# Will this change to a Trainium2 kernel pass its check?

The kernel runs 3 model parts in a row (switch, bloom560, glmedge) on the 8 cores of one Trainium2 chip. It is written with Tile and Bass and kept as a source tree under src/, which a build step joins into one file. The check builds it, runs it in the instruction-level simulator with the race detector on, and compares the outputs with a reference. The source before the change passes.

## The change

~~~diff
--- a/src/common/stream.py
+++ b/src/common/stream.py
@@ -1,8 +1,10 @@
 from dataclasses import dataclass
+from math import prod
 from typing import Callable
 from src.common.kinds import P
 from src.common.order import after
 RING = 4
+AHEAD = 3 * 2 ** 18
 @dataclass
 class Load:
     slot: str
@@ -25,7 +27,10 @@
         sem = self.sems[self.turn % RING]
         self.turn += 1
         with self.env.tc.tile_critical(name="loads", done={(sem, 16 * len(dmas)): tiles}) as section:
-            for dst, src in dmas:
+            for i, (dst, src) in enumerate(dmas):
+                ahead = max(2, AHEAD // (prod(src.shape) * 2))
+                if i >= ahead:
+                    getattr(self.env.nc, queue).wait_ge(sem, 16 * (i - ahead + 1))
                 getattr(self.env.nc, queue).dma_start(out=dst, in_=src).then_inc(sem, 16)
         if behind is not None:
             after(self.env, section, behind)
--- a/src/schedule.py
+++ b/src/schedule.py
@@ -111,7 +111,7 @@
     bl_inputs.spread_bias(env, b)
     bl_qkv.clear_queries(env, b)
     bl_qkv.also(env, b, lambda link: sw_combine.home(env, t, link))
-    keep_warm(env, 14)
+    keep_warm(env, 12)
     env.enter("bl.qkv")
     rest_of_v = bl_qkv.project(env, b)
     env.enter("bl.attn")
~~~

## Review

The change adds a wait on the load semaphore inside the loop of src/common/stream.py and lowers a keep_warm argument in src/schedule.py. How are the semaphores, the ring of turns and the critical section set up in src/common/stream.py?

~~~text
$ cat -n src/common/stream.py | sed -n '1,80p'
1	from dataclasses import dataclass
2	from typing import Callable
3	from src.common.kinds import P
4	from src.common.order import after
5	RING = 4
6	@dataclass
7	class Load:
8	    slot: str
9	    window: str
10	    source: Callable
11	    part: tuple = (0, None)
12	    base: int = 0
13	def matrix(name, tile=None):
14	    def source(env):
15	        w = env.ins[name]
16	        w = w[:, :] if tile is None else w[tile, :, :]
17	        return w.rearrange("(k p) c -> p k c", p=P)
18	    return source
19	class Stream:
20	    def __init__(self, env, loads):
21	        self.env, self.loads, self.tiles, self.turn = env, loads, {}, 0
22	        self.sems = [env.tc.alloc_semaphore(f"stream{i}") for i in range(RING)]
23	        self.small = []
24	    def group(self, tiles, dmas, behind=None, queue="sync"):
25	        sem = self.sems[self.turn % RING]
26	        self.turn += 1
27	        with self.env.tc.tile_critical(name="loads", done={(sem, 16 * len(dmas)): tiles}) as section:
28	            for dst, src in dmas:
29	                getattr(self.env.nc, queue).dma_start(out=dst, in_=src).then_inc(sem, 16)
30	        if behind is not None:
31	            after(self.env, section, behind)
32	    def later(self, tile, dmas):
33	        self.small.append((tile, dmas))
34	    def small_loads(self):
35	        dmas, sem = [dma for _, dmas in self.small for dma in dmas], self.env.tc.alloc_semaphore("small")
36	        with self.env.tc.tile_critical(name="small", done={(sem, 16 * len(dmas)): [tile for tile, _ in self.small]}):
37	            for dst, src in dmas:
38	                self.env.nc.gpsimd.dma_start(out=dst, in_=src).then_inc(sem, 16)
39	    def open(self, window, behind=None):
40	        for load in self.loads:
41	            if load.window == window:
42	                self.group([self.tile(load.slot)], self.dmas(load), behind)
43	    def tile(self, slot):
44	        if slot not in self.tiles:
45	            self.tiles[slot] = self.env.sb(slot)
46	        return self.tiles[slot]
47	    def dmas(self, load):
48	        src, dst, (first, last) = load.source(self.env), self.tile(load.slot), load.part
49	        return [(dst[:, k - load.base, :], src[:, k, :]) for k in range(first, last or src.shape[1])]
50	    def early(self, slot, window):
51	        for load in self.loads:
52	            if (load.slot, load.window) == (slot, window):
53	                for dst, src in self.dmas(load):
54	                    self.env.nc.sync.dma_start(out=dst, in_=src)
55	    def __getitem__(self, slot):
56	        return self.tiles[slot]
~~~

Stream.group takes one of RING = 4 semaphores by turn, and every DMA adds 16 to it with done at 16 * len(dmas). Hazards so far: an intermediate wait that increments of several DMAs in flight can meet, stale counts on a reused semaphore, and a sync queue blocked by the new wait. The printed part of src/common/stream.py does not show how many DMAs a group gets or which queue each caller names, and the number, with the sizes, decides whether the new wait is reached, the queue which engine waits. Which lines in src call group, open, early or small_loads, and which pass a queue?

~~~text
$ grep -rnE '\.group\(|\.open\(|\.early\(|small_loads|queue=|Stream\(' src
src/bloom/inputs.py:30:    env.w.group([tail] + [b["w" + n] for n in "qkv"], dmas)
src/bloom/inputs.py:33:    env.w.group([b["wo"][0]], [(b["wo"][0][:, n, :], rows(env.ins["bloom560_w_o"], env.half * (4 * P * D) + n * P * D, [[D, P], [1, D]]))
src/bloom/inputs.py:37:    env.w.group([b["rows"]], [(b["rows"][0:1, i, :], rows(env.ins[f"bloom560_b_{name}"], 0, [[D, 1], [1, D]]))
src/bloom/mlp.py:48:            env.w.open("bl.hot", made)
src/bloom/mlp.py:81:    env.w.open("gl.hidden", env.arrived(env.g["all"][:, 512:1024]))
src/bloom/qkv.py:20:    env.w.open("bl.qkv", env.note())
src/switch/inputs.py:23:        env.w.group([raw], [(raw[:], env.ins["switch_w_" + name][:, :].rearrange("(p k) c -> p k c", p=P))], behind)
src/switch/inputs.py:35:    env.w.group([mine], [dma for i in range(2) for dma in (
src/switch/inputs.py:38:    env.w.group([t["own"]], own_rows(env, "switch_x", D, t["own"]))
src/switch/inputs.py:44:    env.w.group([t["gates"], t["gown"], t["gm_row"]], [
src/switch/combine.py:17:        env.w.early("sw_down", "experts")
src/schedule.py:58:    env.w.open("start")
src/schedule.py:67:    env.w.small_loads()
src/schedule.py:78:    env.w.open("sw.proj", env.note())
src/schedule.py:91:    env.w.open("experts", env.note())
src/schedule.py:94:    env.w.open("experts, late")
src/schedule.py:97:    env.w.open("gather", env.note())
src/schedule.py:123:    env.w.open("bl.proj", env.note())
src/common/stream.py:24:    def group(self, tiles, dmas, behind=None, queue="sync"):
src/common/stream.py:34:    def small_loads(self):
src/common/stream.py:42:                self.group([self.tile(load.slot)], self.dmas(load), behind)
src/common/env.py:12:        self.w = Stream(self, loads)
src/common/attention.py:40:                self.env.w.open(f"{self.layer}.attn", mm)
~~~

The listing shows no caller naming a queue. It left open how docs treat a wait between several DMAs that raise one semaphore. Which pages and lines in docs speak of DMA increments, partial waits or completion order?

~~~text
$ grep -rnE 'semaphore race|out of order|in order|then_inc|SemaphoreRace|partial' docs
(library or docs, not printed)
~~~

The docs grep pointed to docs/trainium-docs/programming-models/02-tile.md lines 129 to 143 and 326, which name critical sections. What do lines 105 to 180 of that page say about waits inside a body and the semaphore in done?

~~~text
$ cat -n docs/trainium-docs/programming-models/02-tile.md | sed -n '105,183p'
(library or docs, not printed)
~~~

The docs grep also pointed to docs/trainium-docs/engines/05-dma-engines.md line 145 onward, on the reason for sixteen increments, which bears on whether a wait between DMAs can be met by different increments. What do lines 125 to 156 say of partial counts and order within a queue?

~~~text
$ cat -n docs/trainium-docs/engines/05-dma-engines.md | sed -n '125,156p'
(library or docs, not printed)
~~~

The page 02-tile.md states listed counts start at section entry, this core's increments of a listed semaphore wait for the earlier section's full count, and body order stays with the kernel; 05-dma-engines.md warns that with two DMAs in flight on one semaphore the later one can fill a partial count. The source of each Load, which sets the number of DMAs and their shape, was not in the printed lines of src/common/stream.py. Where in src are Load and matrix entries built, with which parts and windows?

~~~text
$ grep -rnE 'Load\(|matrix\(' src
src/bloom/inputs.py:6:    Load("bl_up", "experts, late", matrix("bloom560_w_up"), (0, 7)),
src/bloom/inputs.py:7:    Load("bl_up", "gather", matrix("bloom560_w_up"), (7, 8)),
src/bloom/inputs.py:8:    Load("bl_down", "bl.qkv", matrix("bloom560_w_down"), (0, 12)),
src/bloom/inputs.py:9:    Load("bl_down", "bl.hot", matrix("bloom560_w_down"), (12, 16)),
src/switch/inputs.py:6:    Load("sw_gate", "start", matrix("switch_w_gate", 0)),
src/switch/inputs.py:7:    Load("sw_up", "start", matrix("switch_w_up", 0)),
src/switch/inputs.py:8:    Load("sw_down", "start", matrix("switch_w_down", 0), (0, 4)),
src/switch/inputs.py:9:    Load("sw_down", "sw.proj", matrix("switch_w_down", 0), (4, 8)),
src/switch/inputs.py:10:    Load("sw_down", "experts", matrix("switch_w_down", 0), (8, 12)),
src/common/stream.py:13:def matrix(name, tile=None):
src/glm/inputs.py:3:    Load("gl_gate", "bl.qkv", matrix("glmedge_w_gate")),
src/glm/inputs.py:4:    Load("gl_up", "bl.proj", matrix("glmedge_w_up"), (0, 12)),
src/glm/inputs.py:5:    Load("gl_up", "bl.hot", matrix("glmedge_w_up"), (12, 16)),
src/glm/inputs.py:6:    Load("gl_down", "bl.hot", matrix("glmedge_w_down"), (0, 4)),
src/glm/inputs.py:7:    Load("gl_down_late", "gl.hidden", matrix("glmedge_w_down"), (4, 6), base=4),
~~~

The loads in src/switch/inputs.py, src/bloom/inputs.py and src/glm/inputs.py reach several pieces per group, except bl_up in window gather (7, 8). Which other lines in src wait on or raise a semaphore by hand, and does any wait sit between DMAs on one semaphore?

~~~text
$ grep -rnE 'wait_ge|then_inc|alloc_semaphore|tile_critical' src
src/common/pipe.py:28:        instruction.then_inc(sem, 1)
src/common/pipe.py:33:                self.engine(engine).wait_ge(*mark)
src/common/pipe.py:40:                env.nc.tensor.wait_ge(env.pipe_sem(("step", place, engine, self.set)), before + i + 1)
src/common/pipe.py:46:        with self.env.tc.tile_critical(name=self.name, done=done):
src/common/pipe.py:65:                    self.env.nc.tensor.wait_ge(*ends[i - len(self.banks)])
src/common/stream.py:22:        self.sems = [env.tc.alloc_semaphore(f"stream{i}") for i in range(RING)]
src/common/stream.py:27:        with self.env.tc.tile_critical(name="loads", done={(sem, 16 * len(dmas)): tiles}) as section:
src/common/stream.py:29:                getattr(self.env.nc, queue).dma_start(out=dst, in_=src).then_inc(sem, 16)
src/common/stream.py:35:        dmas, sem = [dma for _, dmas in self.small for dma in dmas], self.env.tc.alloc_semaphore("small")
src/common/stream.py:36:        with self.env.tc.tile_critical(name="small", done={(sem, 16 * len(dmas)): [tile for tile, _ in self.small]}):
src/common/stream.py:38:                self.env.nc.gpsimd.dma_start(out=dst, in_=src).then_inc(sem, 16)
src/common/env.py:24:            self.pipe_sems[key] = self.tc.alloc_semaphore("_".join(str(x) for x in key))
~~~

The grep over src shows stream semaphores raised in line 29 of src/common/stream.py, with the hand waits in src/common/pipe.py on other semaphores. The Load lists show groups with up to twelve named parts but not their column widths. What are the dimensions in the config files of src?

~~~text
$ grep -rnE '^[A-Z_, ]+ = |env\.sb\(.sw_raw|"(sw_gate|sw_up|sw_down|gl_gate|gl_up|gl_down|bl_up|bl_down)"' src
src/main.py:3:ALL = ("core_a", "core_b", "hbm")
src/main.py:4:PAIR = ("core_a", "core_b")
src/bloom/config.py:1:TOKENS = 1024
src/bloom/config.py:2:D = 1024
src/bloom/config.py:3:KD = D // 128
src/bloom/config.py:4:NEW = 768
src/bloom/config.py:5:KQ = NEW // 128
src/bloom/config.py:6:TAIL = (D - NEW) // KQ
src/bloom/config.py:7:F = 4096
src/bloom/config.py:8:FH = F // 2
src/bloom/config.py:9:KF = FH // 128
src/bloom/config.py:10:EPS = 1e-5
src/bloom/config.py:11:SPAN = 1024
src/bloom/config.py:12:MASKED = -1.0e30
src/bloom/output.py:5:PARTS = {"odd": (1, slice(0, HALF), slice(0, 1024))} | {n: (0, slice(HALF, P), cols) for n, cols in enumerate(COLS)}
src/bloom/inputs.py:5:BL_LOADS = [
src/bloom/inputs.py:6:    Load("bl_up", "experts, late", matrix("bloom560_w_up"), (0, 7)),
src/bloom/inputs.py:7:    Load("bl_up", "gather", matrix("bloom560_w_up"), (7, 8)),
src/bloom/inputs.py:8:    Load("bl_down", "bl.qkv", matrix("bloom560_w_down"), (0, 12)),
src/bloom/inputs.py:9:    Load("bl_down", "bl.hot", matrix("bloom560_w_down"), (12, 16)),
src/bloom/mlp.py:7:AHEAD = 7
src/bloom/mlp.py:8:HALF = P // 2
src/bloom/mlp.py:12:    accumulate(env, bank[:], ((env.w["bl_up"][:, k, f * P:(f + 1) * P], tokens(k)) for k in range(KD)))
src/bloom/mlp.py:20:COLS = (slice(0, 512), slice(512, 1024))
src/bloom/mlp.py:21:ENDS = (slice(512, 768), slice(768, 1024))
src/bloom/mlp.py:27:    accumulate(env, bank, ((b["hid"][:, f, cols], env.w["bl_down"][:, f, part]) for f in range(KF)))
src/bloom/project.py:12:PIECES = (slice(0, 512), slice(512, 768), slice(768, 1024))
src/bloom/plan.py:3:BL_SLOTS = [
src/bloom/plan.py:12:    Slot("bl_up", (KD, FH), "sw.proj", "bl.cold"),
src/bloom/plan.py:13:    Slot("bl_down", (KF, D), "bl.norm", "bl.last"),
src/bloom/attend.py:5:ORDER = (7, 6, 5, 4, 3, 2, 1, 0)
src/bloom/qkv.py:5:PARTS = ((0, 2), (2, 4), (4, 6))
src/switch/experts.py:6:COLS = EXPERTS * SLOTS
src/switch/experts.py:7:HALF = SLOTS // STACK
src/switch/experts.py:19:RING = ["mid", "low", "mid", "low"]
src/switch/experts.py:25:            for i, w in enumerate((env.w["sw_gate"], env.w["sw_up"])):
src/switch/experts.py:42:            pairs = [(t["hid"][:, f, j * P:(j + 1) * P], env.w["sw_down"][:, f, part]) for f in range(KF)]
src/switch/config.py:1:TOKENS = 1024
src/switch/config.py:2:TILES = TOKENS // 128
src/switch/config.py:3:D = 768
(117 lines in all)
~~~

In src/bloom/inputs.py bl_down takes twelve parts in window bl.qkv with D = 1024 in src/bloom/config.py, so the added wait is reached; page 05-dma-engines.md line 152 warns but states no detector rule. In src/schedule.py line 114 keeps warm with 14, which becomes 12. Where is keep_warm defined, and does its count enter any ring, bank or semaphore?

~~~text
$ grep -rnE 'keep_warm|def after|def note|def arrived|stream[0-9]|\.sems' src
src/bloom/norm.py:3:from src.common.linear import evacuate, keep_warm
src/bloom/norm.py:32:    keep_warm(env, 6, "wide")
src/bloom/project.py:6:from src.common.linear import keep_warm
src/bloom/project.py:32:    keep_warm(env, 6, "wide")
src/bloom/project.py:34:    keep_warm(env, 2, "wide")
src/switch/qkv.py:3:from src.common.linear import accumulate, evacuate, keep_warm
src/switch/qkv.py:23:    keep_warm(env, 12, "half")
src/switch/qkv.py:31:    keep_warm(env, 2, "half")
src/switch/qkv.py:37:    keep_warm(env, 6, "half")
src/schedule.py:10:from src.common.linear import keep_warm, spread
src/schedule.py:79:    keep_warm(env, 3, "low")
src/schedule.py:83:    keep_warm(env, 6, "half")
src/schedule.py:86:    keep_warm(env, 18)
src/schedule.py:114:    keep_warm(env, 14)
src/schedule.py:126:    keep_warm(env, 5, "wide")
src/common/stream.py:22:        self.sems = [env.tc.alloc_semaphore(f"stream{i}") for i in range(RING)]
src/common/stream.py:25:        sem = self.sems[self.turn % RING]
src/common/order.py:7:def after(env, late, early, sync=True, why="order by hand"):
src/common/env.py:29:    def arrived(self, tile):
src/common/env.py:32:    def note(self):
src/common/linear.py:7:def keep_warm(env, turns, bank="mid"):
src/common/exchange.py:11:        self.sems = list(self.cc.sems)
src/common/exchange.py:12:        self.own, self.sent = self.sems.pop() if own else None, [0] * ARMS
src/common/exchange.py:16:        taken, self.sems = self.sems[:count], self.sems[count:]
~~~

The keep_warm definition was placed at src/common/linear.py line 7, and src/common/stream.py line 25 is where the stream semaphores are picked. What do lines 1 to 40 of src/common/linear.py do with turns: which tiles, banks and engines, and is a semaphore raised by hand there?

~~~text
$ cat -n src/common/linear.py | sed -n '1,40p'
1	from src.common.kinds import ACT, ALU, F32, P
2	def accumulate(env, out, pairs):
3	    pairs = list(pairs)
4	    mms = [env.nc.tensor.matmul(out, lhsT=lhsT, rhs=rhs, start=i == 0, stop=i == len(pairs) - 1)
5	           for i, (lhsT, rhs) in enumerate(pairs)]
6	    return mms[0], mms[-1]
7	def keep_warm(env, turns, bank="mid"):
8	    ps = env.ps(bank, [P, 512], F32)
9	    for _ in range(turns):
10	        last = env.nc.tensor.matmul(ps[:], lhsT=env.consts.ident[:], rhs=env.consts.warm[:], start=True, stop=True)
11	    return last
12	def pieces(env, widths, product, each):
13	    at = 0
14	    for n, width in enumerate(widths):
15	        part = slice(at, at + width)
16	        ps = env.ps("low" if n % 2 else "mid", [P, width], F32)
17	        product(ps, part)
18	        each(ps, part)
19	        at += width
20	def spread(env, out, row, engines):
21	    width = row.shape[-1] // len(engines)
22	    for n, on in enumerate(engines):
23	        part = slice(n * width, (n + 1) * width)
24	        ps = env.ps("low", [P, width], F32)
25	        accumulate(env, ps[:], [(env.consts.ones[0:1, :], row[:, part])])
26	        evacuate(env, out[:, part], ps[:], on)
27	def evacuate(env, out, in_, on, scale=None, bias=None):
28	    nc = env.nc
29	    if on == "act":
30	        if scale is None and bias is None:
31	            return nc.scalar.copy(out=out, in_=in_)
32	        if bias is None:
33	            return nc.scalar.mul(out=out, in_=in_, mul=scale)
34	        return nc.scalar.activation(out=out, in_=in_, func=ACT.Identity, bias=bias, scale=1.0 if scale is None else scale)
35	    if scale is None and bias is None:
36	        return nc.vector.tensor_copy(out=out, in_=in_)
37	    if bias is None:
38	        return nc.vector.tensor_scalar(out=out, in0=in_, scalar1=scale, scalar2=None, op0=ALU.mult)
39	    if scale is None:
40	        return nc.vector.tensor_scalar(out=out, in0=in_, scalar1=bias, scalar2=None, op0=ALU.add)
~~~

keep_warm only repeats matmuls on one bank. The detector's exact rule was not in the lines read. Does the check report the partial wait of Stream.group?

## Verdict

1. The change puts waits on nc.sync between DMAs of one group in src/common/stream.py and lowers keep_warm from 14 to 12 in src/schedule.py.
2. Before, Stream.group issued each DMA without a wait of its own in the body. The done entry, 16 * len(dmas), was the one value asked of the semaphore by a group, and it needs the full sum.
3. Now bl_down in window bl.qkv (src/bloom/inputs.py line 8) has 12 pieces of 128 rows by D = 1024: 786432 // (128 * 1024 * 2) = 3. At i = 3 sync waits for 16 while DMAs 0, 1 and 2, adding 48, are in flight.
4. 05-dma-engines.md line 147 says each SDMA engine taking part in a DMA raises the semaphore behind its own data, and line 152 that a later DMA in flight can fill the count, so early shares of DMAs 1 and 2 can fill the 16 before DMA 0 has landed. No wait in the body orders these increments. This weighs most, as a semaphore race likely reported at the wait although no data depends on it. The detector's rule was not read, so this stays an inference.
5. Reused semaphores: 02-tile.md line 157 says that for a listed semaphore Tile adds the entry count to the body's own wait_ge and holds increments for the previous section; line 174 excepts those from other cores, and here they come from the body's own DMAs. This hazard is closed.
6. Blocked sync queue: each wait asks for 16 * (i - ahead + 1), at most 16 * (i - 1), from DMAs issued earlier in the same body. Those need nothing behind the wait. No deadlock from the wait itself.
7. keep_warm (src/common/linear.py lines 7 to 11) issues complete matmuls with start and stop, and turns enters no count.

Forecast: semaphore race.

## The check

~~~text
tile_stack_switch_bloom560_glmedge.py: 43 modules, 1910 lines
E   concourse.bass_interp.WorkerRaceCondition: Worker process crashed during simulation: 1 (exit code 1), 2 (exit code 1), 3 (exit code 1), 4 (exit code 1), 5 (exit code 1), 6 (exit code 1), 7 (exit code 1), 8 (exit code 1)
E   Worker 1 raised bass_rust.SemaphoreRace: SP (I-823) waits for semaphore $103 stream2 >= 80, which can be met by SP (I-820) (incremented it to 80) and also by SP (I-821) (incremented it to 96): on hardware the wait may pass after either.
E   (The other workers' errors are in this exception's `raised`, and on stderr.)
1 failed
~~~

## Finding the cause

The check answered with SemaphoreRace on stream2: SP waits for at least 80, which SP I-820 and SP I-821 can both meet. A cure with a semaphore for each DMA in flight needs more of them. What does the library say on how many alloc_semaphore may hand out?

~~~text
$ grep -rnE 'def alloc_semaphore|NUM_HWDGE_SEMS|out of semaphores|no free semaphore|[Ss]emaphores? (left|exhausted)|extras_given_up|spare' lib/concourse/tile.py
(library or docs, not printed)
~~~

The race message names stream2 on the SP engine but not the group. Does check.log print the load, the other workers' messages or a count of semaphores in use?

~~~text
$ grep -rnE 'SemaphoreRace|stream[0-9]|semaphores|loads' check.log
29:bass_rust.SemaphoreRace: SP (I-823) waits for semaphore $103 stream2 >= 80, which can be met by SP (I-820) (incremented it to 80) and also by SP (I-821) (incremented it to 96): on hardware the wait may pass after either.
43:bass_rust.SemaphoreRace: SP (I-823) waits for semaphore $103 stream2 >= 80, which can be met by SP (I-820) (incremented it to 80) and also by SP (I-821) (incremented it to 96): on hardware the wait may pass after either.
57:bass_rust.SemaphoreRace: SP (I-823) waits for semaphore $103 stream2 >= 80, which can be met by SP (I-820) (incremented it to 80) and also by SP (I-821) (incremented it to 96): on hardware the wait may pass after either.
71:bass_rust.SemaphoreRace: SP (I-823) waits for semaphore $103 stream2 >= 80, which can be met by SP (I-820) (incremented it to 80) and also by SP (I-821) (incremented it to 96): on hardware the wait may pass after either.
85:bass_rust.SemaphoreRace: SP (I-823) waits for semaphore $103 stream2 >= 80, which can be met by SP (I-820) (incremented it to 80) and also by SP (I-821) (incremented it to 96): on hardware the wait may pass after either.
99:bass_rust.SemaphoreRace: SP (I-823) waits for semaphore $103 stream2 >= 80, which can be met by SP (I-820) (incremented it to 80) and also by SP (I-821) (incremented it to 96): on hardware the wait may pass after either.
113:bass_rust.SemaphoreRace: SP (I-823) waits for semaphore $103 stream2 >= 80, which can be met by SP (I-820) (incremented it to 80) and also by SP (I-821) (incremented it to 96): on hardware the wait may pass after either.
127:bass_rust.SemaphoreRace: SP (I-823) waits for semaphore $103 stream2 >= 80, which can be met by SP (I-820) (incremented it to 80) and also by SP (I-821) (incremented it to 96): on hardware the wait may pass after either.
142:E   Worker 1 raised bass_rust.SemaphoreRace: SP (I-823) waits for semaphore $103 stream2 >= 80, which can be met by SP (I-820) (incremented it to 80) and also by SP (I-821) (incremented it to 96): on hardware the wait may pass after either.
~~~

The semaphores allocated or raised by hand in src were listed for pipe.py, stream.py and env.py, without the number taken by exchanges. Where do lines of src pass a number of sems to the collective context or the build?

~~~text
$ grep -rnE 'sems|pipe_sem|next_pipe_set|TileContext|TileCollective' src
src/main.py:14:def tile_stack_switch_bloom560_glmedge_kernel(tc: tile.TileContext, ins: dict, outs: list) -> None:
src/common/pipe.py:22:        self.counts, self.set = {}, env.next_pipe_set()
src/common/pipe.py:26:        sem = self.env.pipe_sem((*key, self.set))
src/common/pipe.py:40:                env.nc.tensor.wait_ge(env.pipe_sem(("step", place, engine, self.set)), before + i + 1)
src/common/pipe.py:52:                self.release((self.env.pipe_sem((*key, self.set)), value), *left)
src/common/stream.py:24:        self.sems = [env.tc.alloc_semaphore(f"stream{i}") for i in range(RING)]
src/common/stream.py:27:        sem = self.sems[self.turn % RING]
src/common/env.py:10:        self.stack, self.pipe_sems, self.pipe_set = ExitStack(), {}, 0
src/common/env.py:22:    def pipe_sem(self, key):
src/common/env.py:23:        if key not in self.pipe_sems:
src/common/env.py:24:            self.pipe_sems[key] = self.tc.alloc_semaphore("_".join(str(x) for x in key))
src/common/env.py:25:        return self.pipe_sems[key]
src/common/env.py:26:    def next_pipe_set(self):
src/common/exchange.py:8:        self.guard = env.tc.collective(replica_groups=GROUPS, shared_outs=buffers, sems=count + own, stream=stream,
src/common/exchange.py:9:                                       alternate_barrier_sems=not tied)
src/common/exchange.py:11:        self.sems = list(self.cc.sems)
src/common/exchange.py:12:        self.own, self.sent = self.sems.pop() if own else None, [0] * ARMS
src/common/exchange.py:16:        taken, self.sems = self.sems[:count], self.sems[count:]
~~~

The sizes of the switch and glm weights that decide how many semaphores a group gets were cut off in the listing of the dimensions. What are the constants in src/glm?

~~~text
$ grep -rnE '^[A-Z]+ = .*|Slot\(' src/glm
src/glm/config.py:1:D = 2048
src/glm/config.py:3:KD = D // 128
src/glm/config.py:4:KH = KD // 2
src/glm/config.py:5:F = 6144
src/glm/config.py:6:FC = F // 8
src/glm/config.py:7:KF = FC // 128
src/glm/config.py:8:OUT = D // 8
src/glm/config.py:9:EPS = 1e-6
src/glm/plan.py:4:    Slot("gl_gate", (KD, FC), "bl.norm", "gl.hidden"),
src/glm/plan.py:5:    Slot("gl_up", (KD, FC), "bl.proj", "gl.hidden"),
src/glm/plan.py:6:    Slot("gl_down", (4, D), "bl.hot", "gl.down"),
src/glm/plan.py:7:    Slot("gl_down_late", (KF - 4, D), "bl.cold", "gl.down"),
src/glm/plan.py:8:    Slot("gl_fold", (FC,), "bl.hot", "bl.cold", bufs=4),
src/glm/plan.py:9:    Slot("gl_all", (HALF_D,), "bl.proj", "gl.out"),
src/glm/plan.py:10:    Slot("gl_scale", (1,), "gl.hidden", "gl.hidden", "f32"),
src/glm/plan.py:11:    Slot("gl_sums", (2,), "gl.hidden", "gl.hidden", "f32"),
src/glm/plan.py:12:    Slot("gl_sq", (HALF_D // 2,), "gl.hidden", "gl.hidden", bufs=2),
src/glm/plan.py:13:    *(Slot(f"gl_ht{half}", (4, 128), "gl.hidden", "gl.hidden") for half in range(2)),
src/glm/plan.py:14:    Slot("gl_act", (FC // 2,), "gl.hidden", "gl.hidden", "f32", bufs=2),
src/glm/plan.py:15:    Slot("gl_hid", (FC,), "gl.hidden", "gl.down"),
src/glm/plan.py:16:    *(Slot(f"gl_hid_t{n}", (KF // 2, 128), "gl.hidden", "gl.down") for n in range(2)),
src/glm/plan.py:17:    Slot("gl_part", (2, 8, OUT // 2), "gl.down", "gl.out"),
src/glm/plan.py:18:    Slot("gl_parts", (2, 8, OUT // 2), "bl.proj", "gl.out"),
src/glm/plan.py:19:    *(Slot(f"gl_sum{h}", (OUT // 2,), "bl.last", "gl.out") for h in range(2)),
src/glm/plan.py:20:    *(Slot(f"gl_y{h}", (8, OUT // 2), "bl.attn", "gl.out") for h in range(2)),
src/glm/hidden.py:5:HALF = FC // 2
~~~

The constants and slots of src/switch are needed as well, since sw_gate, sw_up and sw_down open first. What constants and slot widths does src/switch have?

~~~text
$ grep -rnE '^[A-Z]+ = .*|Slot\(' src/switch
src/switch/experts.py:6:COLS = EXPERTS * SLOTS
src/switch/experts.py:7:HALF = SLOTS // STACK
src/switch/experts.py:19:RING = ["mid", "low", "mid", "low"]
src/switch/config.py:1:TOKENS = 1024
src/switch/config.py:2:TILES = TOKENS // 128
src/switch/config.py:3:D = 768
src/switch/config.py:4:KD = D // 128
src/switch/config.py:5:HEADS = 12
src/switch/config.py:6:F = 1536
src/switch/config.py:7:KF = F // 128
src/switch/config.py:8:EXPERTS = 8
src/switch/config.py:9:EPS = 1e-6
src/switch/config.py:10:SLOTS = 32
src/switch/config.py:11:ROUNDS = 4
src/switch/config.py:12:STACK = 2
src/switch/config.py:15:ROW = 2047
src/switch/route.py:3:FAR = 4096.0
src/switch/plan.py:5:    Slot("sw_x", (D,), "sw.norm", "sw.norm", bufs=4),
src/switch/plan.py:6:    Slot("sw_sq", (D,), "sw.norm", "sw.norm", bufs=2),
src/switch/plan.py:7:    Slot("sw_ss", (2,), "sw.norm", "sw.norm", "f32", bufs=2),
src/switch/plan.py:8:    Slot("sw_xs", (D,), "sw.norm", "sw.norm", bufs=4),
src/switch/plan.py:9:    *(Slot(f"sw_ht{n}", (4, KD, 128), "sw.norm", "sw.attn") for n in range(2)),
src/switch/plan.py:10:    Slot("sw_raw_w", (KD, 192), "sw.norm", "sw.qkv", bufs=3),
src/switch/plan.py:11:    Slot("sw_ga", (KD,), "sw.norm", "sw.qkv"),
src/switch/plan.py:12:    Slot("sw_wq", (KD, 128), "sw.norm", "sw.qkv"),
src/switch/plan.py:13:    Slot("sw_wk", (KD, 128), "sw.norm", "sw.qkv"),
src/switch/plan.py:14:    Slot("sw_wv", (KD, 128), "sw.norm", "sw.attn"),
src/switch/plan.py:15:    Slot("sw_bias_a", (BIAS_A + 64,), "sw.norm", "sw.attn"),
src/switch/plan.py:16:    Slot("sw_bias_b", (BIAS_B + 64,), "sw.norm", "sw.attn"),
src/switch/plan.py:17:    *(Slot(f"sw_q{n}", (512,), "sw.norm", "sw.attn") for n in range(2)),
src/switch/plan.py:18:    Slot("sw_qb", (512,), "sw.norm", "sw.attn"),
src/switch/plan.py:19:    *(Slot(f"sw_k{n}", (512,), "sw.qkv", "sw.attn") for n in range(2)),
src/switch/plan.py:20:    Slot("sw_v", (8, 128), "sw.attn", "sw.attn"),
src/switch/plan.py:21:    Slot("sw_mix_t", (8, 128), "sw.norm", "sw.proj"),
src/switch/plan.py:22:    Slot("sw_mix_in", (8, 128), "sw.norm", "sw.proj"),
src/switch/plan.py:23:    *(Slot(f"sw_wo{who}", (2, 2, D), "sw.norm", "sw.proj") for who in range(2)),
src/switch/plan.py:24:    Slot("sw_own", (D,), "sw.norm", "sw.proj"),
src/switch/plan.py:25:    Slot("sw_gm", (D,), "sw.norm", "sw.proj"),
src/switch/plan.py:26:    Slot("sw_gm_row", (D,), "sw.norm", "sw.proj", parts=1),
src/switch/plan.py:27:    Slot("sw_x2", (D,), "sw.proj", "sw.combine", "f32"),
(71 lines in all)
~~~

The library lines did not show the total of semaphores; check.log repeats one SemaphoreRace on stream2; src/glm gave constants and slot widths, src/switch the constants, its listing being cut before the slots sw_gate, sw_up and sw_down. With these widths large weight groups get two to four DMAs in flight. Does a semaphore for each DMA in flight make each wait meet a full count?

The message names SP I-823, which waits for stream2 >= 80 while SP I-820 and SP I-821 each can meet it, raising it to 80 and 96. In Stream.group all DMAs of a group add 16 to one semaphore, and the added line wait_ge(sem, 16 * (i - ahead + 1)) asks for a part of the sum while later DMAs of the group are already in flight. Their shares can fill the count before the earlier DMA has landed. The count of earlier groups on the same ring entry is added to the value in the code, likely 64 here. The old code asked for the full sum only at done. In groups with more DMAs than ahead, the patch gives each DMA in flight its own semaphore, so a wait asks for everything the group has issued on it so far; smaller groups keep one semaphore and have no added wait.

~~~diff
--- a/src/common/stream.py
+++ b/src/common/stream.py
@@ -21,16 +21,23 @@
 class Stream:
     def __init__(self, env, loads):
         self.env, self.loads, self.tiles, self.turn = env, loads, {}, 0
-        self.sems = [env.tc.alloc_semaphore(f"stream{i}") for i in range(RING)]
+        self.sems = {}
         self.small = []
+    def lane(self, turn, n):
+        if (turn, n) not in self.sems:
+            self.sems[turn, n] = self.env.tc.alloc_semaphore(f"stream{turn}_{n}")
+        return self.sems[turn, n]
     def group(self, tiles, dmas, behind=None, queue="sync"):
-        sem = self.sems[self.turn % RING]
+        ahead = max(2, AHEAD // max(prod(src.shape) * 2 for _, src in dmas))
+        lanes = ahead if len(dmas) > ahead else 1
+        sems = [self.lane(self.turn % RING, n) for n in range(lanes)]
+        done = {(sem, 16 * len(dmas[n::lanes])): tiles for n, sem in enumerate(sems)}
         self.turn += 1
-        with self.env.tc.tile_critical(name="loads", done={(sem, 16 * len(dmas)): tiles}) as section:
+        with self.env.tc.tile_critical(name="loads", done=done) as section:
             for i, (dst, src) in enumerate(dmas):
-                ahead = max(2, AHEAD // (prod(src.shape) * 2))
+                sem = sems[i % lanes]
                 if i >= ahead:
-                    getattr(self.env.nc, queue).wait_ge(sem, 16 * (i - ahead + 1))
+                    getattr(self.env.nc, queue).wait_ge(sem, 16 * (i // lanes))
                 getattr(self.env.nc, queue).dma_start(out=dst, in_=src).then_inc(sem, 16)
         if behind is not None:
             after(self.env, section, behind)
~~~

The check likely passes: before each added wait only one DMA is in flight on its semaphore, and the wait asks for the full count issued there. The main doubt is whether enough semaphores are free, up to four for each of four ring entries with the widths read.

~~~text
tile_stack_switch_bloom560_glmedge.py: 43 modules, 1917 lines
Relative error of output 0 in the simulator: 4.004e-03
Relative error of output 1 in the simulator: 6.717e-03
Relative error of output 2 in the simulator: 7.653e-03
1 passed
~~~

The fix was run again with one part left out at a time (lines of the changed kernel):
- src/common/stream.py:24: needed; without it: E   TypeError: list indices must be integers or slices, not tuple
- src/common/stream.py:26: needed; without it: E   AttributeError: 'common_stream__Stream' object has no attribute 'lane'. Did you mean: 'later'?
- src/common/stream.py:27: needed; without it: E   KeyError: 0
- src/common/stream.py:29: needed; without it: E   UnboundLocalError: cannot access local variable 'sem' where it is not associated with a value
- src/common/stream.py:31: needed; without it: E   NameError: name 'sem' is not defined
- src/common/stream.py:33: needed; without it: E   concourse.bass_interp.DeadlockException: Deadlock detected!

## Why

In Stream.group of src/common/stream.py, the change made the issuing queue wait for part of a group's count while later DMAs of that group, raising the same semaphore, were already issued. The check stopped with SemaphoreRace: SP I-823 waited for stream2 >= 80, which I-820 (to 80) and I-821 (to 96) could each meet. The message does not name the tile or group. The version that passed gave groups with added waits several semaphores and made each added wait ask for everything the group had so far issued on its semaphore; keep_warm(env, 12) stayed. In these runs, stream waits for the full count that a group had issued on a semaphore by then held, before the change and in the version that passed, while a wait for less, with later increments already issued, failed.

Read before the verdict: src/common/stream.py:1-80, docs/trainium-docs/programming-models/02-tile.md:105-183, docs/trainium-docs/engines/05-dma-engines.md:125-156, src/common/linear.py:1-40.
